# Will this change to a Trainium2 kernel pass its check?

The kernel runs 3 model parts in a row (wavlm, owsm, tinymoe) on the 8 cores of one Trainium2 chip. It is written with Tile and Bass and kept as a source tree under src/, which a build step joins into one file. The check builds it, runs it in the instruction-level simulator with the race detector on, and compares the outputs with a reference. The source before the change passes.

## The change

~~~diff
--- a/src/owsm/load.py
+++ b/src/owsm/load.py
@@ -57,8 +57,9 @@
     load_bias(cx, t)
 def load_wo(cx, t):
     cx.stream.rows(t, WO, cx.ins["owsm_w_o"][:, :])
-def load_wout(cx, t):
-    cx.stream.rows(t, WOUT, cx.ins["owsm_w_out"][:, :])
+def load_wout(cx, t, half):
+    rows = KT * P
+    cx.stream.rows(t, WOUT[2 * half : 2 * half + 2], cx.ins["owsm_w_out"][rows * half : rows * (half + 1), :])
 def load_merge(cx, t, branch):
     at = cx.nc.sync.snap(cx.pid % 2 * (HALF * P) + branch * KT * P)
     cx.stream.rows(t, [MERGE[branch]], cx.ins["owsm_w_merge"][bass.ds(at, HALF * P), :])
--- a/src/owsm/plan.py
+++ b/src/owsm/plan.py
@@ -36,7 +36,6 @@
     book = Book("attn", attn_start)
     t.put(book, **{n: ([P, KT // 2, D // 2], BF) for n in WO + WOUT})
     t.put(book, **{n: ([P, HALF, D], BF) for n in MERGE})
-    t.put(Book("attn", 8 * 1024), toep32=([32, HEADS, SPAN + 96], BF))
     book = Book("ffn")
     t.put(book, **{n: ([P, KT // 2, HID // 2], BF) for n in UP})
     t.put(book, **{n: ([P, KT // 2, D], BF) for n in DOWN})
@@ -53,7 +52,7 @@
     )
     keep("norm_x", NormTiles(t, book, "nx", KT, OWN))
     t.put(book, y1=([OWN, D], BF))
-    t.put(Book("own", 2 * HALF * MERGE_TAPS * P * 2), stat=([1, 2, TOK], F32))
+    t.put(Book("own", 2 * HALF * MERGE_TAPS * P * 2), stat=([1, 2, TOK], F32), toep32=([32, HEADS, SPAN + 96], BF))
     book = Book("work", work_start)
     t.put(
         book,
--- a/src/schedule.py
+++ b/src/schedule.py
@@ -65,6 +65,8 @@
     w_load.load_rows(cx, w)
     o_load.load_vectors(cx, o)
     t_load.load_vectors(cx, t)
+    o_load.load_first(cx, o)
+    o_load.load_qkv(cx, o)
     o_prep.clear(cx, o)
     w_load.turn_tokens(cx, w)
     w.pack.turn(7)
@@ -78,8 +80,7 @@
     w_load.turn_own(cx, w)
     warm(cx, 7, 13)
     cx.stream.after(w_attend.take_mix(cx, w))
-    o_load.load_first(cx, o)
-    o_load.load_wo(cx, o)
+    w_load.load_down(cx, w)
     one, zero = w_out.out_proj(cx, w, 1, 3, 4, 6), w_out.out_proj(cx, w, 0, 1, 2)
     step(one, 3)
     warm(cx, 6, 1)
@@ -101,10 +102,11 @@
     for bank, pack in zip((3, 4, 5), (o.vec, o.tapvec, t.vec)):
         pack.turn(bank)
     finish(o_prep.prepare(cx, o), t_load.tables(cx, t))
+    o_load.spread_bias(cx, o)
     step(ups)
     cx.stream.after(cx.last_mm)
-    o_load.load_qkv(cx, o)
-    t_load.load_past(cx, t, "keys")
+    o_load.load_wo(cx, o)
+    o_load.load_wout(cx, o, 0)
     finish(ups)
     f1.activate(1)
     f0.activate(0)
@@ -117,7 +119,8 @@
     last = w_ffn.last_norm(cx, w, 1, f1, 0)
     step(last)
     cx.stream.after(cx.last_mm)
-    o_load.load_wout(cx, o)
+    o_load.load_wout(cx, o, 1)
+    t_load.load_past(cx, t, "keys")
     weave(last, downs)
     weave(o_hand.take_over(cx, o, w.y0T[:, :, W_OWN + PART :], 0), downs)
     finish(downs)
@@ -129,7 +132,6 @@
     f0.park(w.parked)
     warm(cx, 3, 4)
     use(cx, "gelu")
-    o_load.spread_bias(cx, o)
     inputs = o_cgmlp.inputs(cx, o, (6, 7, 0, 1))
     step(inputs)
     cx.stream.after(cx.last_mm)
--- a/src/wavlm/load.py
+++ b/src/wavlm/load.py
@@ -53,8 +53,9 @@
     ins, s = cx.ins, cx.stream
     wo = ins["wavlm_w_o"][:, :].rearrange("(j r) n -> r j n", r=W)
     s.load([t.wo2[:], t.wo1[:]], [(t.wo2[:], wo[0:P]), (t.wo1[0:64], wo[P:W, 0:2]), (t.wo1[64:P], wo[P:W, 2:4])])
-    s.rows(t, UP, ins["wavlm_w_up"][:, :], cut=1)
-    s.rows(t, DOWN, ins["wavlm_w_down"][:, :])
+    s.rows(t, UP, ins["wavlm_w_up"][:, :])
+def load_down(cx, t):
+    cx.stream.rows(t, DOWN, cx.ins["wavlm_w_down"][:, :])
 def turn_tokens(cx, t):
     for i in range(QT):
         ps = cx.arena.bank(i, "w_xT_ps", BF)
~~~

## Review

The diff moves toep32 from its own attn Book at 8 * 1024 into the own Book beside stat, and moves several weight loads earlier. This look starts at the plan.py hunks: which books, starts and tiles share those bytes?

~~~text
$ cat -n src/owsm/plan.py | sed -n '1,80p'
1	from src.common.arena import Book, Plan
2	from src.common.hw import BF, CORES, F32, P
3	from src.common.norm import NormTiles
4	from src.common.pack import Pack
5	from src.owsm.config import D, HALF, HEADS, HID, KT, MERGE_TAPS, OWN, PAD, QT, SEEN, SPAN, TAPS, TOK, WIDE
6	WO = ["wo0", "wo1"]
7	WOUT = ["wout0", "wout1", "wout2", "wout3"]
8	MERGE = ["merge0", "merge1"]
9	UP = ["up0", "up1"]
10	DOWN = ["down0", "down1"]
11	def make_plan(cx, swap_start, attn_start, work_start):
12	    t = Plan(cx.arena, "o_")
13	    keep = t.__dict__.__setitem__
14	    book = Book("mid")
15	    t.put(
16	        book,
17	        wqkv=([P, KT, 3 * P], BF),
18	        win=([P, KT, 4 * P], BF),
19	        toep=([P, HEADS, SPAN], BF),
20	        xmine=([P, SEEN, OWN], BF),
21	        q0=([P, TOK], BF),
22	        q1=([P, TOK], BF),
23	        k=([P, TOK], BF),
24	        vT=([P, TOK], BF),
25	        v=([P, QT, P], BF),
26	        gate=([P, 2, TOK + 2], BF),
27	        val=([P, 2, TOK], BF),
28	        dev=([P, 2, TOK], BF),
29	        root=([P, TOK], F32),
30	        norm=([P, 2, TOK + 2 * PAD], BF),
31	        diag=([P, 2, TAPS, P], BF),
32	        parts=([P, 3, TOK + 2], BF),
33	    )
34	    t.put(book, **{f"prob{i}": ([P, TOK], BF) for i in range(3)})
35	    t.put(book, **{f"probT{i}": ([P, QT, P], BF) for i in range(3)})
36	    book = Book("attn", attn_start)
37	    t.put(book, **{n: ([P, KT // 2, D // 2], BF) for n in WO + WOUT})
38	    t.put(book, **{n: ([P, HALF, D], BF) for n in MERGE})
39	    t.put(Book("attn", 8 * 1024), toep32=([32, HEADS, SPAN + 96], BF))
40	    book = Book("ffn")
41	    t.put(book, **{n: ([P, KT // 2, HID // 2], BF) for n in UP})
42	    t.put(book, **{n: ([P, KT // 2, D], BF) for n in DOWN})
43	    book = Book("own")
44	    t.put(
45	        book,
46	        mdiag=([P, 2 * HALF, MERGE_TAPS, P], BF),
47	        part=([P, KT, OWN], BF),
48	        x2=([P, KT, OWN], BF),
49	        h=([P, KT, OWN], BF),
50	        hid=([P, KT, 2, OWN], BF),
51	        fpart=([P, KT, OWN], BF),
52	        y1T=([P, KT, OWN], BF),
53	    )
54	    keep("norm_x", NormTiles(t, book, "nx", KT, OWN))
55	    t.put(book, y1=([OWN, D], BF))
56	    t.put(Book("own", 2 * HALF * MERGE_TAPS * P * 2), stat=([1, 2, TOK], F32))
57	    book = Book("work", work_start)
58	    t.put(
59	        book,
60	        sendm=([P, CORES, 2, WIDE], BF),
61	        sendg=([P, CORES, 2, 2, WIDE], BF),
62	        pair=([P, 2 * HALF, 2, WIDE], BF),
63	        m=([P, 2 * HALF, 2, OWN], BF),
64	    )
65	    book = Book("swap", swap_start)
66	    t.put(
67	        book,
68	        xh=([P, CORES, SEEN, OWN], BF),
69	        stats=([CORES, 2, TOK], F32),
70	        mixes=([P, CORES, 2, WIDE], BF),
71	        gateds=([P, CORES, 2, 2, WIDE], BF),
72	        back=([P, KT, OWN], BF),
73	        hpeer=([P, KT, OWN], BF),
74	        fback=([P, KT, OWN], BF),
75	    )
76	    keep("swap_end", book.at)
77	    book = cx.const_book
78	    t.put(
79	        book,
80	        bias=([P, 7], F32),
~~~

After the change, toep32 stands behind stat in own, and stat starts at 2 * HALF * MERGE_TAPS * P * 2. This look goes to another file of the diff, src/schedule.py: which calls stand between the moved loads and their users?

~~~text
$ cat -n src/schedule.py | sed -n '36,115p'
36	TRANSFERS += ["o_x", "o_stats", "o_mix", "o_gated0", "o_gated1", "o_merge", "o_ffn_x", "o_ffn_y", "o_y1", "t_x", "t_parts"]
37	def run(tc, ins, outs):
38	    with tc.manual_schedule(engines=ORDERED):
39	        cx = Ctx(tc, ins, outs)
40	        w = w_plan(cx)
41	        o = o_plan(cx, w.swap_end, w.after_out, w.after_y0)
42	        t = t_plan(cx, o.swap_end)
43	        open_exchange(cx, w, o, t)
44	        f0 = wavlm(cx, w, o, t)
45	        owsm(cx, w, o, t, f0)
46	        tinymoe(cx, w, o, t, f0)
47	    cx.close()
48	def open_exchange(cx, w, o, t):
49	    dram = cx.nc.dram_tensor
50	    y0 = [dram(f"y0_block{b}", [CORES - 1, W_OWN, W_D], BF) for b in range(2)]
51	    w.__dict__["y0_all"] = [y[:, :, :] for y in y0]
52	    o.__dict__["y1_all"] = dram("y1_rows", [CORES - 1, O_OWN, O_D], BF)[:, :, :]
53	    cx.nc.gpsimd.memset(t.parts[:], 0.0)
54	    tiles = [w.got, w.peer0, w.peer1, w.back0, w.back1, o.xh, o.stats, o.mixes, o.gateds, o.back, o.hpeer, o.fback, t.hroot, t.parts]
55	    cx.exchange = Exchange(cx, [x[:] for x in tiles] + w.y0_all + [o.y1_all], TRANSFERS)
56	def wavlm(cx, w, o, t):
57	    warm(cx, 7, 15)
58	    w_load.clear(cx, w)
59	    w_load.load_inputs(cx, w)
60	    w_load.load_vectors(cx, w)
61	    use(cx, "exp")
62	    w_load.spread_bias(cx, w)
63	    w_load.load_own(cx, w)
64	    w_load.load_weights(cx, w)
65	    w_load.load_rows(cx, w)
66	    o_load.load_vectors(cx, o)
67	    t_load.load_vectors(cx, t)
68	    o_prep.clear(cx, o)
69	    w_load.turn_tokens(cx, w)
70	    w.pack.turn(7)
71	    w_qkv.two_heads(cx, w)
72	    w_qkv.third_head(cx, w)
73	    attention = w_attend.attend(cx, w)
74	    step(attention)
75	    w_qkv.values(cx, w)
76	    finish(attention)
77	    w_attend.send_mix(cx, w)
78	    w_load.turn_own(cx, w)
79	    warm(cx, 7, 13)
80	    cx.stream.after(w_attend.take_mix(cx, w))
81	    o_load.load_first(cx, o)
82	    o_load.load_wo(cx, o)
83	    one, zero = w_out.out_proj(cx, w, 1, 3, 4, 6), w_out.out_proj(cx, w, 0, 1, 2)
84	    step(one, 3)
85	    warm(cx, 6, 1)
86	    step(one)
87	    step(zero)
88	    step(one)
89	    step(zero)
90	    warm(cx, 6, 4)
91	    finish(one)
92	    f1 = w_ffn.make_ffn(cx, w, 1, ((0, 5), (6, 7)), (4, 3))
93	    f1.give_tokens()
94	    finish(f1.ups(0), zero)
95	    use(cx, "gelu")
96	    f1.activate(0)
97	    f0 = w_ffn.make_ffn(cx, w, 0, ((1, 2), (6, 7)), (2, 3))
98	    f0.give_tokens()
99	    ups = f1.ups(1)
100	    finish(f0.ups(0))
101	    for bank, pack in zip((3, 4, 5), (o.vec, o.tapvec, t.vec)):
102	        pack.turn(bank)
103	    finish(o_prep.prepare(cx, o), t_load.tables(cx, t))
104	    step(ups)
105	    cx.stream.after(cx.last_mm)
106	    o_load.load_qkv(cx, o)
107	    t_load.load_past(cx, t, "keys")
108	    finish(ups)
109	    f1.activate(1)
110	    f0.activate(0)
111	    finish(f1.downs(1))
112	    f1.give_sums()
113	    finish(f1.downs(0), f0.ups(1))
114	    f0.activate(1)
115	    use(cx, "exp")
~~~

This look reads the rest of the schedule from the last hunks of the diff: where do spread_bias, load_past, load_wout and the users of stat and part stand?

~~~text
$ cat -n src/schedule.py | sed -n '116,190p'
116	    downs = f0.downs(1, each=18)
117	    last = w_ffn.last_norm(cx, w, 1, f1, 0)
118	    step(last)
119	    cx.stream.after(cx.last_mm)
120	    o_load.load_wout(cx, o)
121	    weave(last, downs)
122	    weave(o_hand.take_over(cx, o, w.y0T[:, :, W_OWN + PART :], 0), downs)
123	    finish(downs)
124	    f0.give_sums()
125	    return f0
126	def owsm(cx, w, o, t, f0):
127	    own = w.y0T[:, :, W_OWN + PART :]
128	    finish(o_prep.fold_inputs(cx, o, 4), o_prep.fold_qkv(cx, o, 5), f0.downs(0))
129	    f0.park(w.parked)
130	    warm(cx, 3, 4)
131	    use(cx, "gelu")
132	    o_load.spread_bias(cx, o)
133	    inputs = o_cgmlp.inputs(cx, o, (6, 7, 0, 1))
134	    step(inputs)
135	    cx.stream.after(cx.last_mm)
136	    finish(inputs)
137	    o_load.load_merge(cx, o, 0)
138	    o_load.load_merge(cx, o, 1)
139	    o_load.load_ffn(cx, o)
140	    use(cx, "exp")
141	    o_attend.queries_keys(cx, o, (2, 3))
142	    outputs = [w_finish.turn_back(cx, w, 1, 0)]
143	    weave(o_cgmlp.local_stats(cx, o, 4), o_attend.values(cx, o, (5, 6)))
144	    finish(*outputs)
145	    attention, norm = o_attend.attend(cx, o, 5), o_cgmlp.norm_values(cx, o, (6, 7))
146	    finish(attention)
147	    o_win.send_mix(cx, o)
148	    finish(norm)
149	    gate = o_cgmlp.gate(cx, o, (6, 7))
150	    for f in range(2):
151	        step(gate)
152	        o_win.send_gated(cx, o, f)
153	    finish(o_merge.attention_branch(cx, o, 0))
154	    o_merge.smooth(cx, o, 0, 1)
155	    gated = o_merge.gated_branch(cx, o, 2)
156	    step(gated)
157	    cx.stream.after(cx.last_mm)
158	    t_load.load_weights(cx, t)
159	    finish(gated)
160	    o_merge.smooth(cx, o, 1, 3)
161	    merge = o_merge.merge(cx, o, own, (4, 5))
162	    step(merge)
163	    keys = t_load.turn_keys(cx, t, (0, 1))
164	    step(keys, 4)
165	    finish(merge)
166	    weave(o_mlp.norm(cx, o, 4), keys)
167	    use(cx, "silu")
168	    f = o_mlp.make_ffn(cx, o, ((2,), (3,)), (6, 7))
169	    f.give_tokens()
170	    finish(f.ups(0), t_load.fold(cx, t))
171	    f.activate(0)
172	    finish(f.ups(1))
173	    f.activate(1)
174	    finish(f.downs(1))
175	    f.give_sums()
176	    use(cx, "exp")
177	    finish(f.downs(0), keys)
178	    cx.nc.scalar.copy(o.y1T[:], f.finish())
179	def tinymoe(cx, w, o, t, f0):
180	    t_qkv.norm_input(cx, t, o.y1T[:, :, 0:SEQ])
181	    o_mlp.turn_back(cx, o, 6)
182	    finish(w_ffn.last_norm(cx, w, 0, f0, 3))
183	    warm(cx, 7, 3)
184	    t_qkv.project_new(cx, t)
185	    cx.stream.after(cx.last_mm)
186	    t_load.load_past(cx, t, "vals")
187	    t_load.load_out(cx, t)
188	    w_finish.store(cx, w, 1, cx.last_mm)
189	    finish(w_finish.turn_back(cx, w, 0, 7))
190	    t_attend.attend(cx, t)
~~~

In schedule.py spread_bias moves from line 132 to after line 103, so it would precede take_over at line 122. The o_load calls sit in src/owsm/load.py, named by the diff. Which lines of it write toep32, read it, and write the other moved tiles?

~~~text
$ cat -n src/owsm/load.py | sed -n '1,78p'
1	import numpy as np
2	from concourse import bass
3	from src.common.hw import CORES, P
4	from src.common.toeplitz import base_rows, spread_rows
5	from src.owsm.config import HALF, KT, MLP, WIDE
6	from src.owsm.plan import DOWN, MERGE, UP, WO, WOUT
7	def load_vectors(cx, t):
8	    ins, nc = cx.ins, cx.nc
9	    for key in ("g_a", "b_a", "g_g", "b_g", "b_q", "b_k", "b_v", "g_s", "b_s", "g_m", "b_m"):
10	        t.vec.add(key, ins["owsm_" + key][:])
11	    for half in range(2):
12	        at = nc.sync.snap(cx.pid * 256 + half * MLP)
13	        t.vec.add(f"b_in{half}", ins["owsm_b_in"][bass.ds(at, 256)])
14	    t.tapvec.add("taps", ins["owsm_taps"][:, :].rearrange("j f -> (j f)"))
15	    merge = ins["owsm_merge_taps"]
16	    for j in range(3):
17	        for branch in range(2):
18	            at = nc.sync.snap(cx.pid % 2 * (HALF * P) + branch * KT * P)
19	            t.tapvec.add(f"merge{j}{branch}", merge[j, bass.ds(at, HALF * P)])
20	    tiles = [t.vec.tiles.rows, t.tapvec.tiles.rows]
21	    loads = t.vec.loads + t.tapvec.loads
22	    for name, key in (("mb_rows", "b_merge"), ("bo_rows", "b_o"), ("bout_rows", "b_out"), ("bup_rows", "b_mup"), ("bdown_rows", "b_mdown")):
23	        tile = getattr(t, name)
24	        tiles.append(tile)
25	        loads.append((tile[:], ins["owsm_" + key][:].rearrange("(r c) -> r c", c=P)))
26	    table = np.ones((CORES, 2, WIDE), np.float32)
27	    for core in range(CORES):
28	        for u, owner in enumerate((core, core ^ 1)):
29	            table[core, u, 0] = owner > 0
30	            table[core, u, -1] = owner < CORES - 1
31	    table = nc.inline_tensor(table.reshape(CORES, 2 * WIDE), name="owsm_edges")
32	    tiles.append(t.mask)
33	    mask = t.mask[:].rearrange("p u n -> p (u n)")
34	    loads.append((mask, table[bass.ds(cx.pid, 1), :].to_broadcast([HALF, 2 * WIDE])))
35	    cx.stream.load([x[:] for x in tiles], loads)
36	def load_bias(cx, t):
37	    base = t.toep32
38	    cx.stream.load([base[:]], [(base[:], base_rows(cx.ins["owsm_pos_bias"], 0, 1, 32, base.shape[2]))])
39	def spread_bias(cx, t):
40	    v = cx.nc.vector.tensor_copy
41	    spread_rows((v, v, v, v), t.toep[:], t.toep32[:], 32)
42	def load_first(cx, t):
43	    nc, ins, s = cx.nc, cx.ins, cx.stream
44	    pairs = []
45	    for half in range(2):
46	        at = nc.sync.snap(cx.pid * 256 + half * MLP)
47	        cols = ins["owsm_w_in"][:, bass.ds(at, 256)].rearrange("(k p) n -> p k n", p=P)
48	        pairs += [(t.win[:, k : k + 4, half * 256 : (half + 1) * 256], cols[:, k : k + 4, :]) for k in (0, 4)]
49	    s.load([t.win[:]], pairs)
50	def load_qkv(cx, t):
51	    ins, s = cx.ins, cx.stream
52	    pairs = []
53	    for i, key in enumerate("qkv"):
54	        w = ins["owsm_w_" + key][:, :].rearrange("(k p) n -> p k n", p=P)
55	        pairs += [(t.wqkv[:, k : k + 4, i * P : (i + 1) * P], w[:, k : k + 4, :]) for k in (0, 4)]
56	    s.load([t.wqkv[:]], pairs)
57	    load_bias(cx, t)
58	def load_wo(cx, t):
59	    cx.stream.rows(t, WO, cx.ins["owsm_w_o"][:, :])
60	def load_wout(cx, t):
61	    cx.stream.rows(t, WOUT, cx.ins["owsm_w_out"][:, :])
62	def load_merge(cx, t, branch):
63	    at = cx.nc.sync.snap(cx.pid % 2 * (HALF * P) + branch * KT * P)
64	    cx.stream.rows(t, [MERGE[branch]], cx.ins["owsm_w_merge"][bass.ds(at, HALF * P), :])
65	def load_ffn(cx, t):
66	    cx.stream.rows(t, UP, cx.ins["owsm_w_mup"][:, :])
67	    cx.stream.rows(t, DOWN, cx.ins["owsm_w_mdown"][:, :])
~~~

The schedule shows take_over at line 122 between the new spread_bias position and the old one at line 132. This look searches src for the names on and beside the new bytes: who writes or reads part, stat, x2 and toep32, and which file holds take_over?

~~~text
$ grep -rnE 'toep32|\bo?\.?stat\b|t\.part\b|o\.part\b|\.x2\b|def take_over|t\.toep\b|WOUT|o\.h\b|t\.h\b|\.mdiag' src
src/tinymoe/qkv.py:12:    nc.vector.tensor_tensor(t.h[:], x, over(t.r[:], SEEN), ALU.mult)
src/tinymoe/qkv.py:13:    cx.exchange.from_root("t_x", *(x[:].rearrange("p k n -> p (k n)") for x in (t.hroot, t.h)))
src/owsm/handover.py:9:def take_over(cx, t, y0T, bank):
src/owsm/cgmlp.py:22:    nc.scalar.copy(t.stat[:, 0, :], sums[0:1, :])
src/owsm/cgmlp.py:27:    s, q = t.stat[:, 0, :], t.stat[:, 1, :]
src/owsm/cgmlp.py:30:    cx.exchange.gather("o_stats", *(x[:].rearrange("r s n -> r (s n)") for x in (t.stats, t.stat)), "R o f -> S (R o) f")
src/owsm/mlp.py:12:        x=t.h[:],
src/owsm/mlp.py:13:        residual=t.x2[:],
src/owsm/mlp.py:28:    return layer_norm(cx, t.norm_x, t.x2[:], range(KT), D, t.h[:], bank, t.vec.all("g_m"), t.vec.all("b_m"))
src/owsm/merge.py:5:from src.owsm.plan import MERGE, WO, WOUT
src/owsm/merge.py:17:    weights = tiles_of(t, WOUT, KT // 2)
src/owsm/merge.py:24:        convolve(cx, ps[:, i], t.mdiag[:, first + i], lambda j: t.pair[:, first + i, :, j : j + OWN], start=i == 0)
src/owsm/merge.py:30:    cx.nc.vector.tensor_copy(t.part[:], ps)
src/owsm/merge.py:31:    cx.exchange.swap("o_merge", t.back[:], t.part[:])
src/owsm/merge.py:39:    cx.nc.scalar.copy(t.x2[:], ps)
src/owsm/plan.py:7:WOUT = ["wout0", "wout1", "wout2", "wout3"]
src/owsm/plan.py:37:    t.put(book, **{n: ([P, KT // 2, D // 2], BF) for n in WO + WOUT})
src/owsm/plan.py:39:    t.put(Book("attn", 8 * 1024), toep32=([32, HEADS, SPAN + 96], BF))
src/owsm/plan.py:56:    t.put(Book("own", 2 * HALF * MERGE_TAPS * P * 2), stat=([1, 2, TOK], F32))
src/owsm/prepare.py:24:            yield from diagonals(cx, t.mdiag[:, branch * HALF + f], [t.tapvec.col(f"merge{j}{branch}", f) for j in range(MERGE_TAPS)])
src/owsm/attend.py:37:                    bias=t.toep[:, h, at : at + TOK],
src/owsm/load.py:6:from src.owsm.plan import DOWN, MERGE, UP, WO, WOUT
src/owsm/load.py:37:    base = t.toep32
src/owsm/load.py:41:    spread_rows((v, v, v, v), t.toep[:], t.toep32[:], 32)
src/owsm/load.py:61:    cx.stream.rows(t, WOUT, cx.ins["owsm_w_out"][:, :])
~~~

The loads show toep32 filled at load.py line 38 and spread at line 41; the grep shows stat first written at cgmlp.py line 22 and part at merge.py line 30. The bases of mid, own, attn and ffn come from Book and Plan: where is every Book made?

~~~text
$ grep -rnE 'Book\(|class Plan|class Arena|class Stream|def after|def rows|def base_rows|def spread_rows|"own"|"mid"|\.park\b|\.parked|xmine|\.xh\b' src
src/tinymoe/plan.py:7:    t.put(Book("attn"), keys=([P, SEQ, ST, HD], BF))
src/tinymoe/plan.py:8:    book = Book("mid")
src/tinymoe/plan.py:10:    book = Book("mid", 14 * 1024)
src/tinymoe/plan.py:31:    t.put(Book("own"), y2=([SEQ, D], BF), y2T=([P, KT, SEQ], BF))
src/tinymoe/plan.py:32:    book = Book("swap", swap_start)
src/wavlm/plan.py:10:    book = Book("attn")
src/wavlm/plan.py:44:    book = Book("mid")
src/wavlm/plan.py:47:    book = Book("ffn")
src/wavlm/plan.py:50:    book = Book("work")
src/wavlm/plan.py:66:    book = Book("swap")
src/wavlm/ffn.py:28:    if f.parked is None:
src/schedule.py:54:    tiles = [w.got, w.peer0, w.peer1, w.back0, w.back1, o.xh, o.stats, o.mixes, o.gateds, o.back, o.hpeer, o.fback, t.hroot, t.parts]
src/schedule.py:129:    f0.park(w.parked)
src/common/pair_ffn.py:60:        self.parked = tile
src/common/pair_ffn.py:62:        self.cx.nc.vector.tensor_tensor(out, self.parked[:], self.back[:], ALU.add)
src/common/ctx.py:9:        self.const_book = Book("const")
src/common/arena.py:12:    "mid": 46,
src/common/arena.py:13:    "own": 15,
src/common/arena.py:37:class Arena:
src/common/arena.py:49:class Plan:
src/common/stream.py:4:class Stream:
src/common/stream.py:8:    def after(self, instruction):
src/common/stream.py:23:    def rows(self, plan, names, matrix, cut=1):
src/common/toeplitz.py:3:def base_rows(vectors, first, step, rows, width):
src/common/toeplitz.py:6:def spread_rows(copies, tile, base, shift):
src/owsm/handover.py:10:    yield from layer_norm(cx, Narrow(t.norm_x), y0T, REPEAT, D, t.xmine[:], bank)
src/owsm/handover.py:11:    out = t.xh[:].rearrange("p r f n -> p r (f n)")
src/owsm/handover.py:12:    cx.exchange.gather("o_x", out, t.xmine[:].rearrange("p f n -> p (f n)"), "R p f -> S p R f")
src/owsm/handover.py:14:    return t.xh[:, :, k, :]
src/owsm/plan.py:14:    book = Book("mid")
src/owsm/plan.py:20:        xmine=([P, SEEN, OWN], BF),
src/owsm/plan.py:36:    book = Book("attn", attn_start)
src/owsm/plan.py:39:    t.put(Book("attn", 8 * 1024), toep32=([32, HEADS, SPAN + 96], BF))
src/owsm/plan.py:40:    book = Book("ffn")
src/owsm/plan.py:43:    book = Book("own")
src/owsm/plan.py:56:    t.put(Book("own", 2 * HALF * MERGE_TAPS * P * 2), stat=([1, 2, TOK], F32))
src/owsm/plan.py:57:    book = Book("work", work_start)
src/owsm/plan.py:65:    book = Book("swap", swap_start)
~~~

The schedule lines leave open how queues and slots are ordered, and moved loads now stand ahead of others. This look, from cx.stream in load.py, searches src/common/stream.py: where do load, rows and after stand?

~~~text
$ grep -rnE 'def |class |release|priority|wait|chunk|add_dep|tile_pool|\.after' src/common/stream.py
4:class Stream:
5:    def __init__(self, cx):
8:    def after(self, instruction):
10:    def load(self, tiles, pairs, queue=None):
21:    def hold(self, later, earlier):
23:    def rows(self, plan, names, matrix, cut=1):
~~~

The Book lines show mid shared by wavlm/plan.py, owsm/plan.py and tinymoe/plan.py, and take_over using t.norm_x, a tile of own; stream.py holds after at line 8 and hold at line 21. The region table stands in src/common/arena.py near lines 12 and 13: how large is each region, and what does the arena do when tiles overlap?

~~~text
$ cat -n src/common/arena.py | sed -n '1,75p'
1	from contextlib import ExitStack
2	from dataclasses import dataclass
3	from concourse import bass
4	from src.common.hw import BANK, F32, P, size_of
5	KB = 1024
6	SIZES = {
7	    "const": 10.5,
8	    "swap": 24,
9	    "attn": 54,
10	    "ffn": 36.5,
11	    "work": 21.5,
12	    "mid": 46,
13	    "own": 15,
14	}
15	REGIONS, _at = {}, 0
16	for _name, _kb in SIZES.items():
17	    REGIONS[_name] = (int(_at * KB), int(_kb * KB))
18	    _at += _kb
19	class Book:
20	    def __init__(self, region, start=0):
21	        self.base, self.size = REGIONS[region]
22	        self.at, self.region = start, region
23	    def take(self, shape, dtype):
24	        n = size_of(dtype)
25	        for d in shape[1:]:
26	            n *= d
27	        n = -(-n // 32) * 32
28	        here = self.at
29	        self.at += n
30	        assert self.at <= self.size, f"region {self.region}: {self.at} of {self.size} bytes"
31	        return self.base + here
32	@dataclass
33	class Slot:
34	    offset: int
35	    shape: tuple
36	    dtype: object
37	class Arena:
38	    def __init__(self, tc):
39	        self.tc, self.stack = tc, ExitStack()
40	        self.sbuf = self.stack.enter_context(tc.tile_pool(name="arena", bufs=1))
41	        self.psum = self.stack.enter_context(tc.tile_pool(name="banks", bufs=1, space=bass.MemoryType.PSUM))
42	    def tile(self, slot, name):
43	        return self.sbuf.tile(list(slot.shape), slot.dtype, name=name, offset=slot.offset)
44	    def bank(self, i, name, dtype=F32, banks=1):
45	        cols = banks * BANK // size_of(dtype)
46	        return self.psum.tile([P, cols], dtype, name=name, offset=i * BANK)
47	    def close(self):
48	        self.stack.close()
49	class Plan:
50	    def __init__(self, arena, prefix):
51	        self.__dict__.update(arena=arena, prefix=prefix, slots={})
52	    def put(self, book, **tiles):
53	        for name, (shape, dtype) in tiles.items():
54	            self.slots[name] = Slot(book.take(shape, dtype), shape, dtype)
55	    def fresh(self, name):
56	        return self.arena.tile(self.slots[name], self.prefix + name)
57	    def __getattr__(self, name):
58	        if name not in self.slots:
59	            raise AttributeError(name)
60	        self.__dict__[name] = self.fresh(name)
61	        return self.__dict__[name]
~~~

The Book grep pointed to src/wavlm/plan.py lines 10, 44, 47, 50 and 66, where wavlm tiles lie in attn, mid, ffn, work and swap. Which of them share bytes with wqkv, win, wo, wout and the ffn region, and what are attn_start and work_start?

~~~text
$ cat -n src/wavlm/plan.py | sed -n '1,80p'
1	from src.common.arena import Book, Plan
2	from src.common.hw import BF, F32, P
3	from src.common.norm import NormTiles
4	from src.common.pack import Pack
5	from src.wavlm.config import BLOCK, D, HEADS, HID, HT, KT, OWN, PART, QT, SPAN, TAIL, W
6	UP = [f"up{i}" for i in range(KT // 2)]
7	DOWN = [f"down{i}" for i in range(HT // 4)]
8	def make_plan(cx):
9	    t = Plan(cx.arena, "w_")
10	    book = Book("attn")
11	    t.put(
12	        book,
13	        wo2=([P, 4, D], BF),
14	        wo1=([P, 2, D], BF),
15	        own=([P, D], BF),
16	        ownT=([P, KT, 2 * OWN], BF),
17	        mixT2=([P, QT, P], BF),
18	        mixT1=([P, QT, 2, 2, PART], BF),
19	    )
20	    keep(t, "after_out", book.at)
21	    t.put(
22	        book,
23	        xT=([P, KT, BLOCK], BF),
24	        wq=([P, KT, W], BF),
25	        wk=([P, KT, W], BF),
26	        wv=([P, KT, W], BF),
27	        wqk2=([P, KT, P], BF),
28	        q0=([P, BLOCK], BF),
29	        q1=([P, BLOCK], BF),
30	        q2=([P, BLOCK], BF),
31	        k01=([P, BLOCK], BF),
32	        k2=([P, BLOCK], BF),
33	        v=([P, QT, W], BF),
34	        bv=([P, W], BF),
35	        head=([P, HEADS, BLOCK], BF),
36	        tail=([P, HEADS, SPAN], BF),
37	        send=([P, QT, W], BF),
38	    )
39	    mark = book.at
40	    t.put(book, **{f"x{i}_": ([P, D], BF) for i in range(QT)})
41	    book.at = mark
42	    t.put(book, **{f"prob{i}": ([P, BLOCK], BF) for i in range(3)})
43	    t.put(book, **{f"probT{i}": ([P, QT, P], BF) for i in range(3)})
44	    book = Book("mid")
45	    t.put(book, head32=([32, HEADS, BLOCK + 96], BF), tail32=([32, HEADS, SPAN + 6 * TAIL], BF))
46	    keep(t, "x", [t.fresh(f"x{i}_") for i in range(QT)])
47	    book = Book("ffn")
48	    t.put(book, **{name: ([P, 2, HID // 2], BF) for name in UP})
49	    t.put(book, **{name: ([P, 4, D], BF) for name in DOWN})
50	    book = Book("work")
51	    t.put(book, y0T=([P, KT, 2 * OWN], BF), y0=([OWN, 2, D], BF))
52	    keep(t, "after_y0", book.at)
53	    for b in "10":
54	        t.put(
55	            book,
56	            **{
57	                "pre" + b: ([P, KT, OWN], BF),
58	                "x" + b: ([P, KT, OWN], BF),
59	                "hid" + b: ([P, HT, 2, OWN], BF),
60	                "part" + b: ([P, KT, OWN], BF),
61	                "post" + b: ([P, KT, OWN], BF),
62	            },
63	        )
64	        keep(t, "norm" + b, NormTiles(t, book, "n" + b, KT, OWN))
65	    t.put(book, parked=([P, KT, OWN], F32))
66	    book = Book("swap")
67	    t.put(book, got=([P, QT, W], BF))
68	    for b in "01":
69	        t.put(book, **{"peer" + b: ([P, KT, OWN], BF), "back" + b: ([P, KT, OWN], BF)})
70	    keep(t, "swap_end", book.at)
71	    book = cx.const_book
72	    t.put(
73	        book,
74	        bo_rows=([KT, P], BF),
75	        bup_rows=([HT, P], BF),
76	        bdown_rows=([KT, P], BF),
77	        mx=([P, HEADS * QT], F32),
78	        sm=([P, HEADS * QT], F32),
79	    )
80	    keep(t, "pack", Pack(cx, book, "wvec", 28))
~~~

The plan lines give sizes by name, so the constants decide whether toep32 reaches norm_x, which take_over uses at handover.py line 10. Which values have SPAN, TOK, HEADS, HALF, OWN, KT and MERGE_TAPS?

~~~text
$ grep -rnE '^(P|D|HALF|HEADS|HID|KT|MERGE_TAPS|OWN|PAD|QT|SEEN|SPAN|TAPS|TOK|WIDE|SEQ|ST|HD|PAST|CORES|W|REPEAT|ORDERED)\b.*=|^[A-Z, ]+ = |t\.put|self\.\w+ = |F32\)|BF\)|def |    +(self|queue|for|if|s|nc|tile|cx|return|yield)\b.*' src/owsm/config.py
1:D, TOK, HID, MLP = 1024, 384, 2048, 2048
2:KT = D // 128
3:SEEN = 6
4:REPEAT = [0, 1, 2, 3, 4, 5, 0, 1]
5:HD, HEADS = 64, 2
6:QT = TOK // 128
7:OWN = TOK // 8
8:WIDE = OWN + 2
9:HALF = KT // 2
10:TAPS, MERGE_TAPS = 9, 3
11:PAD = TAPS // 2
12:SPAN = 640
13:SCALE = 0.125
14:EIGHT = ("core_a", "core_b", "hbm")
15:SHARDS = {
~~~

The grep of stream.py showed load at line 10, after at line 8, hold at line 21 and rows at line 23, without their bodies. How does each load choose its queue, and what does a load wait on after cx.stream.after?

~~~text
$ cat -n src/common/stream.py | sed -n '1,45p'
1	from concourse import mybir
2	RING = 14
3	WAIT = mybir.DependencyInfo(mybir.DependencyClass.Sync, mybir.DependencyReason.DATA)
4	class Stream:
5	    def __init__(self, cx):
6	        self.cx, self.n, self.held = cx, 0, None
7	        self.sems = [cx.tc.alloc_semaphore(f"stream{i}") for i in range(RING)]
8	    def after(self, instruction):
9	        self.held = instruction
10	    def load(self, tiles, pairs, queue=None):
11	        cx = self.cx
12	        sem = self.sems[self.n % RING]
13	        self.n += 1
14	        queue = queue or cx.nc.sync
15	        with cx.tc.tile_critical(name=f"load{self.n}", done={(sem, 16 * len(pairs)): list(tiles)}) as section:
16	            for out, in_ in pairs:
17	                queue.dma_start(out=out, in_=in_).then_inc(sem, 16)
18	        if self.held is not None:
19	            self.hold(section, self.held)
20	            self.held = None
21	    def hold(self, later, earlier):
22	        self.cx.tc.add_manual_dep(later, earlier.ins.name, WAIT, reason="keeps the DMA engines free for a transfer")
23	    def rows(self, plan, names, matrix, cut=1):
24	        rows = matrix.rearrange("(k p) n -> p k n", p=128)
25	        at = 0
26	        for name in names:
27	            tile = getattr(plan, name)
28	            k = tile.shape[1]
29	            self.load([tile[:]], [(tile[:, i : i + cut, :], rows[:, at + i : at + i + cut, :]) for i in range(0, k, cut)])
30	            at += k
~~~

Stream.load cycles 14 semaphores with no choice by name; stream.py does not show how Tile guards reuse. toep32 takes 9216 to 12160 in own (6144 + 3072 + 2944), and norm_x starts at 11520. Two points remain, from plan.py line 54 and schedule.py line 103: are NormTiles made lazily, and does tables write tinymoe tiles in mid?

~~~text
$ grep -rnE 'class NormTiles|class Narrow|def tables|(plan|t)\.put\(Book|put\(book, \*\*|put\(book, [a-z]+=|fresh\(|getattr\(|setattr|cos|rope|base_rows|spread_rows|self\.(plan|t|tiles|make|slots) ?=|(table|mask|bias|base|sin|slope|rot|ids|iota|past)[a-z0-9_]*=\(\[|norm_x|parts=\(' src
src/tinymoe/plan.py:7:    t.put(Book("attn"), keys=([P, SEQ, ST, HD], BF))
src/tinymoe/plan.py:9:    t.put(book, vals=([P, SEQ, ST, HD], BF), wo2=([P, D], BF), wo1=([HD, D], BF))
src/tinymoe/plan.py:19:        rot=([SEQ, 4, 2, HD], BF),
src/tinymoe/plan.py:31:    t.put(Book("own"), y2=([SEQ, D], BF), y2T=([P, KT, SEQ], BF))
src/tinymoe/plan.py:33:    t.put(book, hroot=([P, SEEN, SEQ], BF), parts=([P, CORES, KT, SEQ], BF))
src/tinymoe/plan.py:35:    t.put(book, cos=([SEQ, 4, 2, HALF], F32), sin=([SEQ, 4, 2, HALF], F32), turn=([SEQ, 2, HALF], BF), mine=([ROWS, P], BF))
src/tinymoe/load.py:7:    for i, key in enumerate(("cos", "sin")):
src/tinymoe/load.py:12:    tile = getattr(t, name)
src/tinymoe/load.py:24:def tables(cx, t):
src/tinymoe/load.py:26:    for i, tile in enumerate((t.cos, t.sin)):
src/tinymoe/qkv.py:20:    nc.vector.tensor_tensor(t.t0[:], parts, t.cos[:], ALU.mult)
src/wavlm/plan.py:40:    t.put(book, **{f"x{i}_": ([P, D], BF) for i in range(QT)})
src/wavlm/plan.py:42:    t.put(book, **{f"prob{i}": ([P, BLOCK], BF) for i in range(3)})
src/wavlm/plan.py:43:    t.put(book, **{f"probT{i}": ([P, QT, P], BF) for i in range(3)})
src/wavlm/plan.py:46:    keep(t, "x", [t.fresh(f"x{i}_") for i in range(QT)])
src/wavlm/plan.py:48:    t.put(book, **{name: ([P, 2, HID // 2], BF) for name in UP})
src/wavlm/plan.py:49:    t.put(book, **{name: ([P, 4, D], BF) for name in DOWN})
src/wavlm/plan.py:65:    t.put(book, parked=([P, KT, OWN], F32))
src/wavlm/plan.py:67:    t.put(book, got=([P, QT, W], BF))
src/wavlm/plan.py:69:        t.put(book, **{"peer" + b: ([P, KT, OWN], BF), "back" + b: ([P, KT, OWN], BF)})
src/wavlm/ffn.py:7:    get = lambda name: getattr(t, f"{name}{b}")
src/wavlm/ffn.py:17:        up=[getattr(t, UP[k // 2])[:, k % 2, :] for k in range(KT)],
src/wavlm/ffn.py:18:        down=[getattr(t, DOWN[k // 4])[:, k % 4, :] for k in range(HT)],
src/wavlm/ffn.py:27:    post = getattr(t, f"post{b}")
src/wavlm/ffn.py:33:    yield from layer_norm(cx, getattr(t, f"norm{b}"), post[:], range(KT), D, out, norm_bank, t.pack.all("g_m"), t.pack.all("b_m"))
src/wavlm/out_proj.py:21:    pre, x = getattr(t, f"pre{b}"), getattr(t, f"x{b}")
src/wavlm/out_proj.py:23:    yield from layer_norm(cx, getattr(t, f"norm{b}"), pre[:], range(KT), D, x[:], norm_bank, t.pack.all("g_a"), t.pack.all("b_a"))
src/wavlm/attend.py:38:                    prob=lambda n=n: t.fresh(f"prob{n % 3}"),
src/wavlm/attend.py:39:                    probT=lambda n=n: t.fresh(f"probT{n % 3}")[:],
src/wavlm/load.py:4:from src.common.toeplitz import base_rows, spread_rows
src/wavlm/load.py:25:    cx.stream.load([t.head32[:]], [(t.head32[:], base_rows(bias, 896, 1, 32, t.head32.shape[2]))], cx.nc.scalar)
src/wavlm/load.py:26:    pairs = [(t.tail32[PART * c : PART * (c + 1)], base_rows(bias, BLOCK + TAIL * c, 1, PART, t.tail32.shape[2])) for c in range(2)]
src/wavlm/load.py:30:    spread_rows((v, v, v, v), t.head[:], t.head32[:], 32)
src/wavlm/load.py:31:    spread_rows((a, a, p, p), t.tail[:], t.tail32[:], 2 * TAIL)
src/schedule.py:34:ORDERED = {getattr(mybir.EngineType, e) for e in ("PE", "Activation", "DVE", "SP")}
src/common/pair_ffn.py:25:    @property
src/common/norm.py:12:class NormTiles:
src/common/norm.py:14:        plan.put(book, **{name + "_c": ([P, m, n], BF), name + "_sq": ([P, m, n], BF), name + "_r": ([P, n], F32)})
src/common/norm.py:17:        return self.plan.fresh(self.name + part)
src/common/arena.py:55:    def fresh(self, name):
(75 lines in all)
~~~

NormTiles is lazy: norm.py line 17 calls plan.fresh on use, so norm_x opens in take_over. tables touches t.cos and t.sin at load.py line 26; the printed lines do not show their region for certain, nor any other tile it writes. Tile's guard on semaphore reuse was not read and stays open. Does the changed kernel pass?

## Verdict

1. The change puts toep32 behind stat in own, moves win, wqkv, bias and the first half of wout earlier, moves wavlm DOWN, wo and keys later, splits wout, and moves spread_bias from schedule line 132 to after line 103.
2. toep32 lies at 9216 to 12160 (6144 + 3072 + 2944), over hid, fpart, y1T and the first 640 bytes of norm_x at 11520. take_over (line 122) uses norm_x, but the spread now precedes it, and norm.py line 17 opens norm tiles on use. The new tile likely waits for the spread. stat ends at 9216, so it is clear. mdiag ends at 6144 and is clear.
3. win, wqkv and toep lie in mid. wavlm places head32 and tail32 there, and their spread (line 62) precedes the new loads.
4. wo precedes keys in both orders, and wo is used at line 153 after keys.
5. wout halves take 1024 rows each for two tiles of 4 row blocks, the same rows as before.
6. DOWN loads right behind line 80, before make_ffn at line 92 takes the tiles. The hold on take_mix concerns earlier work, so no cycle is seen.
7. Open: the 14 stream semaphores pair other loads now. The old order already reuses one (wo0 and down1, if keys is one load) before line 153, so a failure is unlikely. The region of cos and sin is open too. The norm_x overlap weighs most and comes out ordered.

Forecast: passes.

## The check

~~~text
tile_stack_wavlm_owsm_tinymoe.py: 42 modules, 1767 lines
Relative error of output 0 in the simulator: 5.339e-03
Relative error of output 1 in the simulator: 7.684e-03
Relative error of output 2 in the simulator: 8.363e-03
1 passed
~~~

## What the pass rests on

The run passed with three relative errors below 9e-03, so the norm_x overlap held in the new order. The safety likely rests on spread_bias standing before take_over. In lib/concourse/tile.py, which lines say what happens to a tile whose bytes an overlapping later tile takes, and what a late read of it does?

~~~text
$ grep -rnE 'offset.*overlap|overlap|released|auto.?release|use.after|waiting for tile slot|stale' lib/concourse/tile.py
(library or docs, not printed)
~~~

The lines found in tile.py show nothing of a late read. Tile pools accept an offset in arena.py line 43. Where do lib files define the slot of a tile with an explicit offset and its release, and which error covers a late use?

~~~text
$ grep -rnE 'offset: *(int|Optional)|def tile\(|[Rr]elease[sd]? (the|of|when|after|at|before)|deadlocked waiting|after (it was )?release|same offset' lib/concourse
(library or docs, not printed)
~~~

From the slot rule of an offset tile, this look turns to the pages on Tile. What do docs say of tiles given an offset, of their release, and of a use of an older tile once a newer one covers its bytes?

~~~text
$ grep -rnE 'offset=|overlap|releas|deadlock' docs
(library or docs, not printed)
~~~

The lib grep pointed to tile_rust.pyi line 111 for the tile call, with no rule on late reads; the docs grep pointed to docs/trainium-docs/programming-models/02-tile.md lines 36 to 54, which let tiles with offsets overlap. What does that page say of an access to an older tile after the newer one is written?

~~~text
$ cat -n docs/trainium-docs/programming-models/02-tile.md | sed -n '44,85p'
(library or docs, not printed)
~~~

The page 02-tile.md says of SBUF and PSUM tiles placed with offset= that the first write of one waits until each tile that was written before it and shares bytes with it has had its last use. toep32 shares 640 bytes with norm_x. What does the check report when spread_bias stands behind take_over again?

The place of spread_bias, after line 103 and before take_over, guards the bytes that toep32 now shares with norm_x (from 11520 in own, while toep32 ends at 12160). With the spread back in front of o_cgmlp.inputs, toep32 is still in use when layer_norm in take_over first writes norm_x. That write must wait for the last spread copy, which now stands behind take_over on the vector engine. The waits close a cycle, so the build should refuse the kernel.

~~~diff
--- a/src/schedule.py
+++ b/src/schedule.py
@@ -102,7 +102,6 @@
     for bank, pack in zip((3, 4, 5), (o.vec, o.tapvec, t.vec)):
         pack.turn(bank)
     finish(o_prep.prepare(cx, o), t_load.tables(cx, t))
-    o_load.spread_bias(cx, o)
     step(ups)
     cx.stream.after(cx.last_mm)
     o_load.load_wo(cx, o)
@@ -132,6 +131,7 @@
     f0.park(w.parked)
     warm(cx, 3, 4)
     use(cx, "gelu")
+    o_load.spread_bias(cx, o)
     inputs = o_cgmlp.inputs(cx, o, (6, 7, 0, 1))
     step(inputs)
     cx.stream.after(cx.last_mm)
~~~

The build should stop with a deadlock from Tile's scheduler: the first write of an o_nx tile waits for the release of o_toep32, whose spread copies stand behind it on the vector engine. No core should run.

~~~text
tile_stack_wavlm_owsm_tinymoe.py: 42 modules, 1767 lines
E   concourse.bass_interp.DeadlockException: Deadlock detected!
E   Tile o_nx_c_2344 (needed by I-2374, InstTensorScalarPtr from src/common/norm.py:8) is waiting for a slot of tag 'offset=208640 bytes=768 bufs=1 align_bytes=32' of pool 'arena' (bufs=1); live tiles on the bytes of that tag's free slots: o_toep32_341.
E   If tiles on the same bytes must be live at the same time, give one of them other bytes, for example with offset= or a larger ring window.
Core 0 deadlocked waiting for tile slot o_nx_c_2344 (space=SB, bytes=98304, tag=Some("offset=208640 bytes=768 bufs=1 align_bytes=32_arena_97")) in I-2374
(cores stuck: [0]; every core's waits and its program are in check.log)
1 failed
~~~

## Why

In the changed src/owsm/plan.py, toep32 takes bytes 9216 to 12160 of own, and o_nx_c, first written in take_over, begins at 11520. By 02-tile.md, the first write of an SBUF or PSUM tile placed with offset= waits for the last use of previously written tiles that share its bytes. With spread_bias, the reader of toep32, before take_over, the check passed. With it alone moved behind, Tile's scheduler stopped the build: o_nx_c waited for a slot while o_toep32 was live there. The runs do not isolate the other moved loads or the reuse of stream semaphores.

In these runs, with toep32 on part of o_nx_c's bytes, the spread before take_over held and the spread after it failed; before the change, with toep32 in attn, off those bytes, the later spread held.

Read before the verdict: src/owsm/plan.py:1-80, src/schedule.py:36-115, src/schedule.py:116-190, src/owsm/load.py:1-78, src/common/arena.py:1-75, src/wavlm/plan.py:1-80, src/common/stream.py:1-45.
